# Will this change to a Trainium2 kernel pass its check?

The kernel runs 3 model parts in a row (swinl, fnetl, tinyllama) on the 8 cores of one Trainium2 chip. It is written with Tile and Bass and kept as a source tree under src/, which a build step joins into one file. The check builds it, runs it in the instruction-level simulator with the race detector on, and compares the outputs with a reference. The source before the change passes.

## The change

~~~diff
--- a/src/common/arena.py
+++ b/src/common/arena.py
@@ -3,11 +3,12 @@
     "const": 7680,
     "w_in": 24576,
     "w_o": 9216,
-    "w_mlp1": 73728,
+    "w_mlp1": 9216,
     "w_dft": 32768,
     "w_mlp2": 16384,
+    "w_l3": 69632,
     "x1": 25600,
-    "x2": 22880,
+    "x2": 17760,
 }
 class Arena:
     def __init__(self, nc):
--- a/src/fnetl/first_norm.py
+++ b/src/fnetl/first_norm.py
@@ -9,6 +9,6 @@
     k.at["x1b"] = done
     k.give([done], 4)
     k.at["x1f"] = k.dve.mark(nc.vector.scalar_tensor_tensor(out=t["x1f"][:], in0=t["t1"][:], scalar=t["mv3"][:, 3:4], in1=t["b_a0"][:], op0=OP.mult, op1=OP.add))
-def send(k, a, blocks):
-    rows.send(k, f"x1g{a}", k.t["x1g"], k.t["x1b"], a, blocks, k.at["x1b"])
+def send(k, a, blocks, *after):
+    rows.send(k, f"x1g{a}", k.t["x1g"], k.t["x1b"], a, blocks, k.at["x1b"], *after)
 
--- a/src/fnetl/fourier.py
+++ b/src/fnetl/fourier.py
@@ -3,29 +3,30 @@
     nc, t = k.nc, k.t
     k.take(bank)
     k.pe.wait(k.at[f"xg{n}"], k.at["tT"])
-    out = k.arena.bank(bank)[:, :256].rearrange("p (m c) -> p m c", c=128)
-    for m in range(2):
-        f = 2 * n + m
+    out = k.arena.bank(bank)[:, :384].rearrange("p (m c) -> p m c", c=128)
+    for m in range(3):
+        f = 3 * n + m
         for a in range(3):
             inst = nc.tensor.matmul(out[:, m, :], lhsT=t["xg"][:, a, 128 * f : 128 * f + 128], rhs=t["tT"][:, a].rearrange("p j c -> p (j c)"), start=a == 0, stop=a == 2)
     lane.wait(k.pe.mark(inst))
-    k.at[f"pq{n}"] = copy(k, lane, t["pq"][:, 2 * n : 2 * n + 2].rearrange("p m j c -> p m (j c)"), out)
+    k.at[f"pq{n}"] = copy(k, lane, t["pq"][:, 3 * n : 3 * n + 3].rearrange("p m j c -> p m (j c)"), out)
     k.give([k.at[f"pq{n}"]], bank)
 def residual(k):
     nc, t = k.nc, k.t
     k.take(4)
-    k.pe.wait(k.at["y0_2"])
+    k.pe.wait(k.at["y0c1"])
     y = k.arena.bank(4)
     own, y0 = t["ident"][:, 80:128], t["y0"]
     nc.tensor.matmul(y[0:48, :], lhsT=own, rhs=y0[:, 0:512], start=True, stop=False, skip_group_check=True)
     nc.tensor.matmul(y[64:112, 0:256], lhsT=own, rhs=y0[:, 512:768], start=True, stop=False, skip_group_check=True)
-    nc.tensor.matmul(y[64:112, 256:512], lhsT=own, rhs=y0[:, 0:256], start=False, stop=False, skip_group_check=True)
+    inst = nc.tensor.matmul(y[64:112, 256:512], lhsT=own, rhs=y0[:, 0:256], start=False, stop=False, skip_group_check=True)
+    k.at["y0_read"] = k.pe.mark(inst)
 def channels(k):
     nc, t = k.nc, k.t
     y = k.arena.bank(4)
     for j, name in enumerate(("cos_d", "sin_d")):
         for kt in range(8):
-            k.pe.wait(k.at[f"{name}{kt // 4}"], k.at[f"pq{kt % 6 // 2}"])
+            k.pe.wait(k.at[f"{name}{kt // 4}"], k.at[f"pq{kt % 6 // 3}"])
             for h in range(2):
                 inst = nc.tensor.matmul(
                     y[64 * h : 64 * h + 64, :],
--- a/src/fnetl/mlp.py
+++ b/src/fnetl/mlp.py
@@ -32,7 +32,12 @@
         lane.wait(last[n])
         done.append(copy(k, lane, t["part2"][:, a, 512 * n : 512 * n + 512], k.arena.bank(b0 + n)))
         k.give([done[n]], b0 + n)
-    k.exchange.send(f"red2_{a}", t["red2"][:, a, :], t["part2"][:, a, :], *done, rearrange="R (S b) f -> S (R b) f")
+    k.at[f"part2_{a}"] = done
+    if a == 2:
+        send(k, a)
+def send(k, a, *after):
+    t = k.t
+    k.exchange.send(f"red2_{a}", t["red2"][:, a, :], t["part2"][:, a, :], k.at[f"part2_{a}"], *after, rearrange="R (S b) f -> S (R b) f")
 def second_norm(k, blocks, out, banks):
     nc, t = k.nc, k.t
     b, b_stats = banks
--- a/src/fnetl/plan.py
+++ b/src/fnetl/plan.py
@@ -6,10 +6,11 @@
     ("w_dn2", "w_mlp2", 8192, [128, 4, 1024], BF16),
     ("rows2", "w_mlp2", 0, [1, 4, 1024], BF16),
     ("t_rows", "w_mlp2", 8192, [48, 2, 384], BF16),
-    ("g_a0", "x2", 18432, [128, 512], BF16),
-    ("b_a0", "x2", 19456, [128, 512], BF16),
-    ("g_b0", "x2", 20480, [128, 512], BF16),
-    ("b_b0", "x2", 21504, [128, 512], BF16),
+    ("g_a0", "x2", 12288, [128, 512], BF16),
+    ("b_a0", "x2", 13312, [128, 512], BF16),
+    ("g_b0", "x2", 14336, [128, 512], BF16),
+    ("b_b0", "x2", 15360, [128, 512], BF16),
+    ("y1r", "x2", 16384, [128, 512], BF16),
     ("b_up2b", "const", 5280, [128, 4], BF16),
     ("b_up2", "const", 5312, [128, 4], F32),
     ("st3", "const", 5344, [128, 6], F32),
@@ -17,15 +18,14 @@
     ("tT", "w_o", 0, [128, 3, 2, 64], BF16),
     ("pq", "w_o", 768, [128, 6, 2, 64], BF16),
     ("b_dn2", "w_o", 2304, [1, 1024], BF16),
-    ("xT", "w_in", 0, [128, 8, 3, 128], BF16),
-    ("hid2", "w_in", 6144, [128, 4, 3, 128], BF16),
-    ("part2", "w_in", 9216, [128, 3, 1024], BF16),
-    ("x1f", "w_in", 15360, [128, 512], F32),
-    ("t1", "w_in", 17408, [128, 512], F32),
-    ("x1b", "w_in", 19456, [128, 512], BF16),
-    ("y1c", "w_in", 21248, [128, 512], BF16),
-    ("y1r", "w_in", 22272, [128, 512], BF16),
-    ("x1g", "x2", 0, [128, 3, 1024], BF16),
+    ("x1f", "w_o", 4352, [128, 512], F32),
+    ("x1b", "w_o", 6400, [128, 512], BF16),
+    ("y1c", "w_o", 7424, [128, 512], BF16),
+    ("t1", "w_in", 19200, [128, 512], F32),
+    ("x1g", "w_l3", 45056, [128, 3, 1024], BF16),
+    ("xT", "w_dft", 0, [128, 8, 3, 128], BF16),
+    ("hid2", "w_dft", 6144, [128, 4, 3, 128], BF16),
+    ("part2", "w_dft", 9216, [128, 3, 1024], BF16),
     ("red2", "x1", 7680, [128, 3, 1024], BF16),
     ("y1g", "x1", 13824, [128, 3, 1024], BF16),
 ]
--- a/src/schedule.py
+++ b/src/schedule.py
@@ -51,12 +51,12 @@
     k.stream.until("w_o")
     fnetl_loads.small(k)
     tiny_loads.small(k)
-    k.stream.until("w_up1_3")
+    k.stream.until("cos_d1")
     consts.windows(k)
     fnetl_loads.tables(k)
+    k.at["y0_zero"] = k.pool.mark(nc.gpsimd.memset(t["y0"][:], 0.0))
     attention.run(k)
     nc.scalar.preload_act_table(ACT.Gelu_apprx_tanh)
-    k.stream.until("sin_d1", k.at["mix2"])
     oproj.begin(k)
     mix.transpose(k, 0, 7)
     oproj.add(k, 0)
@@ -65,58 +65,78 @@
     tables.spread(k, (2, 3, 5, 6))
     mix.transpose(k, 2, 7)
     oproj.add(k, 2)
+    k.stream.until("sin_d0", k.at["mix_got2"])
     ln_in.more_columns(k)
-    k.pe.wait(k.at["w_up1_0"])
-    hot = t["w_up1"][:, 0, :512]
+    k.pe.wait(k.at["w_up1"])
+    hot = t["w_up1"][:].rearrange("p k c -> p (k c)")[:, :512]
     warm(k, 6, 7, hot)
     ln_mid.normalize(k)
     ln_mid.transposed(k)
+    ln_mid.send(k, "c")
     consts.pairs(k)
+    fnetl_loads.bias_row(k, k.at["x1_1"])
+    ln_mid.send(k, "d", k.at["h2cg"])
     tables.transpose(k)
-    mlp.up(k, (4, 5, 6, 0))
-    fnetl_loads.bias_row(k, k.at["x1_1"])
-    mlp.down(k, (1, 2, 3))
-    k.stream.until("w_gate0", k.at["y0_2"])
+    warm(k, 12, 7, hot)
+    mlp.up(k, "c", (4, 5, 6))
+    k.stream.until("sin_d1", k.at["h2cg"])
+    mlp.down(k, "c", (0, 2, 4), (k.dve, k.act))
+    for i in range(3):
+        mlp.send(k, "c", i)
+    mlp.up(k, "d", (6, 7))
+    k.dve.wait(k.at["y0_zero"])
+    mlp.finish(k, "c", 0, ((64, 128),))
     fourier.residual(k)
+    mlp.down(k, "d", (6, 2), (k.act, k.act))
+    warm(k, 4, 5, hot)
     fourier.positions(k, 0, 5, k.dve)
     fourier.positions(k, 1, 6, k.act)
-    warm(k, 6, 7, t["w_dn1"][:, 0, :])
-    fourier.positions(k, 2, 5, k.dve)
+    k.stream.until("w_gate0", k.at["xg1"])
+    ln_mid.send(k, "e", k.at["xg1"])
+    for i in range(2):
+        mlp.send(k, "d", i)
     fourier.channels(k)
     first_norm.run(k)
+    mlp.up(k, "e", (6, 7, 0))
+    mlp.down(k, "e", (6, 0, 2), (k.act, k.act))
     first_norm.send(k, 2, 1)
     k.stream.until("w_gate1", k.at["x1b"])
-    warm(k, 8, 7, t["cos_d"][:, 0, :])
     rows.transpose(k, 2, "x1g2", (2, 3))
+    first_norm.send(k, 0, 2, k.at["x1g2_1"])
     mlp2.up(k, 2, 3, (0, 1, 6, 5))
-    first_norm.send(k, 0, 2)
     mlp2.down(k, 2, 2, 4, (k.dve, k.act))
-    k.stream.until("w_up32", k.at["hid2_2_3"])
     for a in range(2):
         rows.transpose(k, a, "x1g0", (2, 3))
+    k.stream.until("w_up32", k.at["hid2_2_3"])
     mlp2.up(k, 0, 2, (6, 7))
+    for i in range(3):
+        mlp.send(k, "e", i, k.at["red2_2"])
     done = mlp2.second_norm(k, (2,), t["y1c"][:], (0, 1))
     k.at["y1c_own"] = done
     rows.send(k, "y1c", t["y1g"], t["y1c"], 2, 1, done)
-    k.stream.until("w_dn3_3", done)
+    k.stream.until("w_dn3_3", done, k.at["xT1_1"])
     mlp2.down(k, 0, 0, 6, (k.act, k.act))
     mlp2.down(k, 1, 0, 6, (k.act, k.act))
+    for a in range(2):
+        mlp2.send(k, a, k.at["y1c_1"])
     inputs.gain(k)
     inputs.transposed(k)
     inputs.scale(k)
     gate_up.matmuls(k, 0)
     gate_up.silu(k, 0)
+    mlp.finish(k, "d", 6, ((0, 32),), k.at["y0_read"])
+    mlp.finish(k, "e", 6, ((32, 64), (64, 80)), k.at["y0_read"])
+    mlp.send_rest(k, k.at["y0d1"], k.at["y0e1"])
     done = mlp2.second_norm(k, (0, 1), t["y1r"][:], (6, 7))
     rows.send(k, "y1r", t["y1g"], t["y1r"], 0, 2, done)
     gate_up.matmuls(k, 1)
     gate_up.silu(k, 1)
-    mlp.send_rest(k, k.at["hid3_1"])
     gate_up.transpose(k, 0)
     down.first_half(k)
     gate_up.transpose(k, 1)
     down.second_half(k)
+    seen(k, "outs0", *(k.at[n] for n in ("y0ng", "xg0", "xg1")))
     seen(k, "outs1", *(k.at[n] for n in ("y1c_0", "y1c_1", "y1r_0", "y1r_1")))
-    seen(k, "outs0", *(k.at[n] for n in ("y0ng", "xg0", "xg1", "xg2")))
     down.finish(k)
     seen(k, "outs2", *(k.at[f"y2g_{n}"] for n in range(4)))
 
--- a/src/shards.py
+++ b/src/shards.py
@@ -11,6 +11,9 @@
         "swinl_w_v": (None, HALF),
         "swinl_b_v": (HALF,),
         "swinl_pos_bias": (HALF, None),
+        "swinl_w_up": (None, ALL),
+        "swinl_b_up": (ALL,),
+        "swinl_w_down": (ALL, None),
         "fnetl_w_m0up": (None, ALL),
         "fnetl_b_m0up": (ALL,),
         "fnetl_w_m0down": (ALL, None),
--- a/src/swinl/config.py
+++ b/src/swinl/config.py
@@ -1,9 +1,8 @@
 D, HEADS, HD = 768, 12, 32
 SCALE = 0.176776695
 EPS = 1e-5
-HIDDEN_TILES = 24
-OUT_CHUNKS = 3
-CHUNK = D // OUT_CHUNKS
+HIDDEN_TILES = 3
+BATCHES = {"c": (5, 8), "d": (0, 2), "e": (2, 5)}
 VW = 33
 COLS = {"g_a": 0, "b_a": 6, "g_m": 12, "b_m": 18, "b_up": 24}
 ROWS = {"b_q": 48, "b_k": 51}
--- a/src/swinl/ln_in.py
+++ b/src/swinl/ln_in.py
@@ -14,7 +14,7 @@
     k.give([k.at["cols_in"]], 2)
 def more_columns(k):
     k.dve.wait(k.at["colb"])
-    k.at["cols"] = k.dve.mark(k.nc.vector.tensor_copy(k.t["cols"][:, 12:48], k.t["colb"][:, 12:48]))
+    k.at["cols"] = k.dve.mark(k.nc.vector.tensor_copy(k.t["cols"][:, 12:27], k.t["colb"][:, 12:27]))
 def col(k, name, i):
     c = COL[name] + i
     return k.t["cols"][:, c : c + 1]
--- a/src/swinl/ln_mid.py
+++ b/src/swinl/ln_mid.py
@@ -1,6 +1,6 @@
 from src.common import norm
 from src.common.types import ACT, BF16, OP
-from src.swinl.config import EPS
+from src.swinl.config import BATCHES, EPS
 from src.swinl.ln_in import col
 def normalize(k):
     nc, t = k.nc, k.t
@@ -31,10 +31,15 @@
             inst = nc.tensor.transpose(pt[:, j, :], xn[:, kt, :], t["ident"][:])
         (k.dve, k.act)[half].wait(k.pe.mark(inst), k.at["cols"])
         banks.append(pt)
-    for j in range(3):
-        a = k.dve.mark(nc.vector.tensor_scalar(out=t["h2T"][:, j, :], in0=banks[0][:, j, :], scalar1=col(k, "g_m", j), scalar2=col(k, "b_m", j), op0=OP.mult, op1=OP.add))
-        b = k.act.mark(nc.scalar.activation(t["h2T"][:, 3 + j, :], banks[1][:, j, :], ACT.Identity, bias=col(k, "b_m", 3 + j), scale=col(k, "g_m", 3 + j)))
-        k.at[f"h2T{j}"], k.at[f"h2T{3 + j}"] = a, b
+    for batch, (lo, hi) in BATCHES.items():
+        for j in range(3):
+            src, dst = [b[:, j, 16 * lo : 16 * hi] for b in banks], t["h2" + batch]
+            a = k.dve.mark(nc.vector.tensor_scalar(out=dst[:, j, :], in0=src[0], scalar1=col(k, "g_m", j), scalar2=col(k, "b_m", j), op0=OP.mult, op1=OP.add))
+            b = k.act.mark(nc.scalar.activation(dst[:, 3 + j, :], src[1], ACT.Identity, bias=col(k, "b_m", 3 + j), scale=col(k, "g_m", 3 + j)))
+        k.at["h2" + batch] = [a, b]
     k.give([a], 2)
     k.give([b], 3)
+def send(k, batch, *after):
+    src, dst = k.t["h2" + batch][:].rearrange("p k c -> p (k c)"), k.t[f"h2{batch}g"][:].rearrange("p r k c -> p r (k c)")
+    k.exchange.send(f"h2{batch}g", dst, src, k.at["h2" + batch], *after, repeat="R p c -> S p R c")
 
--- a/src/swinl/loads.py
+++ b/src/swinl/loads.py
@@ -13,9 +13,7 @@
         src = bass.AP(pb.tensor, pb.offset + 2047 * i + 768, [[1, 32], [4 * 2047, 3], [1, 480]])
         out.append((f"vtab{i}", t["vtab"][32 * i : 32 * i + 32, :, :], src))
     out += [("w_v", t["w_v"][:], runs(ins["swinl_w_v"])), ("w_o", t["w_o"][:], tiled(ins["swinl_w_o"]))]
-    up, down = runs(ins["swinl_w_up"]), runs(ins["swinl_w_down"])
-    out += [(f"w_up1_{i}", t["w_up1"][:, i : i + 1, :], up[:, i : i + 1, :]) for i in range(6)]
-    return out + [(f"w_dn1_{i}", t["w_dn1"][:, 6 * i : 6 * i + 6, :], down[:, 6 * i : 6 * i + 6, :]) for i in range(4)]
+    return out + [("w_up1", t["w_up1"][:], runs(ins["swinl_w_up"])), ("w_dn1", t["w_dn1"][:], runs(ins["swinl_w_down"]))]
 def small(k):
     t, ins = k.t, k.ins
     rows = [(t["rows"][3 * i : 3 * i + 3, :], ins["swinl_" + n].rearrange("(k p) -> k p", p=128)) for i, n in enumerate(ROWS)]
--- a/src/swinl/mlp.py
+++ b/src/swinl/mlp.py
@@ -1,36 +1,60 @@
+from src.common.lanes import copy
 from src.common.types import ACT, OP
-from src.swinl.config import CHUNK, HIDDEN_TILES, OUT_CHUNKS
+from src.swinl.config import BATCHES, HIDDEN_TILES
 from src.swinl.ln_in import col
-from src.swinl.qkv import ORDER
-def up(k, banks):
+def up(k, batch, banks):
     nc, t = k.nc, k.t
+    lo, hi = BATCHES[batch]
+    blocks = hi - lo
     w = t["w_up1"][:].rearrange("p k (c m) -> p k m c", m=HIDDEN_TILES)
+    k.pe.wait(k.at[f"h2{batch}g"], k.at["w_up1"])
     for m in range(HIDDEN_TILES):
         b = banks[m % len(banks)]
         k.take(b)
-        out = k.arena.bank(b)[:, :128]
-        for i, kt in enumerate(ORDER):
-            k.pe.wait(k.at[f"h2T{kt}"], k.at[f"w_up1_{kt}"])
-            inst = nc.tensor.matmul(out, lhsT=w[:, kt, m, :], rhs=t["h2T"][:, kt, :], start=i == 0, stop=i == 5)
+        out = k.arena.bank(b)[:, : 128 * blocks]
+        for kt in range(6):
+            inst = nc.tensor.matmul(out, lhsT=w[:, kt, m, :], rhs=t[f"h2{batch}g"][:, :, kt, :], start=kt == 0, stop=kt == 5)
         k.act.wait(k.pe.mark(inst))
-        k.at[f"hid1_{m}"] = k.act.mark(nc.scalar.activation(t["hid1"][:, m, :], out, ACT.Gelu_apprx_tanh, bias=col(k, "b_up", m)))
-        k.give([k.at[f"hid1_{m}"]], b)
-def down(k, banks):
+        dst = t["hid" + batch][:, m].rearrange("p a (r b) -> p r a b", b=16)
+        src = out.rearrange("p (r a b) -> p r a b", a=blocks, b=16)
+        k.at[f"hid{batch}{m}"] = k.act.mark(nc.scalar.activation(dst, src, ACT.Gelu_apprx_tanh, bias=col(k, "b_up", m)))
+        k.give([k.at[f"hid{batch}{m}"]], b)
+def down(k, batch, banks, lanes):
     nc, t = k.nc, k.t
-    for n in range(OUT_CHUNKS):
-        b, c = banks[n], slice(CHUNK * n, CHUNK * n + CHUNK)
-        k.take(b)
-        out = k.arena.bank(b)[:, :CHUNK]
+    k.pe.wait(k.at["w_dn1"], *(k.at[f"hid{batch}{m}"] for m in range(HIDDEN_TILES)))
+    lo, hi = BATCHES[batch]
+    for i in range(hi - lo):
+        done, b0 = [], banks[i % len(banks)]
+        k.take(b0, b0 + 1)
+        for n, lane in enumerate(lanes):
+            out = k.arena.bank(b0 + n)[:, :384]
+            for m in range(HIDDEN_TILES):
+                inst = nc.tensor.matmul(out, lhsT=t["hid" + batch][:, m, i, :], rhs=t["w_dn1"][:, m, 384 * n : 384 * n + 384], start=m == 0, stop=m == 2)
+            lane.wait(k.pe.mark(inst))
+            done.append(copy(k, lane, t["part" + batch][:, i, 384 * n : 384 * n + 384], out))
+            k.give([done[n]], b0 + n)
+        k.at[f"part{batch}{i}"] = done
+def send(k, batch, i, *after):
+    dst, src = (k.t[name + batch][:, i, :] for name in ("red", "part"))
+    k.exchange.send(f"red{batch}{i}", dst, src, k.at[f"part{batch}{i}"], *after, rearrange="R (S b) f -> S (R b) f")
+def finish(k, batch, b0, rows, *after):
+    nc, t = k.nc, k.t
+    lo, hi = BATCHES[batch]
+    k.take(b0, b0 + 1)
+    for n in range(2):
+        c, out = slice(384 * n, 384 * n + 384), k.arena.bank(b0 + n)[:, :384]
         nc.tensor.matmul(out, lhsT=t["ones"][:], rhs=t["b_dn1"][:, c], start=True, stop=False)
-        for m in range(HIDDEN_TILES):
-            k.pe.wait(k.at[f"hid1_{m}"], k.at[f"w_dn1_{m // 6}"])
-            inst = nc.tensor.matmul(out, lhsT=t["hid1"][:, m, :], rhs=t["w_dn1"][:, m, c], start=False, stop=m == HIDDEN_TILES - 1)
-        k.at["down1"] = k.pe.mark(inst)
-        k.dve.wait(k.at["down1"], k.at["x1s1"])
-        done = k.dve.mark(nc.vector.tensor_tensor(out=t["y0"][:, c], in0=out, in1=t["x1"][:, c], op=OP.add))
-        k.give([done], b)
-        k.at[f"y0_{n}"] = done
-        k.exchange.send(f"xg{n}", t["xg"][:, :, c], t["y0"][80:128, c], done, repeat="R (a b) f -> S (R b) a f", sizes={"a": 3})
+        for g in range(lo, hi):
+            k.pe.wait(k.at[f"red{batch}{g - lo}"])
+            at = 128 - 16 * g
+            inst = nc.tensor.matmul(out, lhsT=t["wsel"][:, at : at + 128], rhs=t["red" + batch][:, g - lo, c], start=False, stop=g == hi - 1)
+        k.dve.wait(k.pe.mark(inst), k.at["x1s1"], *after)
+        for r0, r1 in rows:
+            done = k.dve.mark(nc.vector.tensor_tensor(out=t["y0"][r0:r1, c], in0=out[r0:r1, :], in1=t["x1"][r0:r1, c], op=OP.add))
+        k.give([done], b0 + n)
+        k.at[f"y0{batch}{n}"] = done
+        if batch == "c":
+            k.exchange.send(f"xg{n}", t["xg"][:, :, c], t["y0"][80:128, c], done, repeat="R (a b) f -> S (R b) a f", sizes={"a": 3})
 def send_rest(k, *after):
     k.exchange.send("y0ng", k.t["y0ng"][:], k.t["y0"][:80, :], *after, repeat="R (g b) f -> S (R b) g f", sizes={"g": 5})
 
--- a/src/swinl/plan.py
+++ b/src/swinl/plan.py
@@ -5,8 +5,8 @@
     ("w_v", "w_in", 9216, [128, 6, 384], BF16),
     ("vtab", "w_in", 13824, [128, 3, 480], BF16),
     ("w_o", "w_o", 0, [128, 6, 768], BF16),
-    ("w_up1", "w_mlp1", 0, [128, 6, 3072], BF16),
-    ("w_dn1", "w_mlp1", 36864, [128, 24, 768], BF16),
+    ("w_up1", "w_mlp1", 0, [128, 6, 384], BF16),
+    ("w_dn1", "w_mlp1", 4608, [128, 3, 768], BF16),
     ("colb", "const", 1152, [128, 48], BF16),
     ("rows", "const", 1248, [6, 128], BF16),
     ("cols", "const", 1504, [128, 60], F32),
@@ -33,10 +33,23 @@
     ("b_v", "x1", 24128, [1, 384], BF16),
     ("x1", "x2", 0, [128, 768], F32),
     ("xn2", "x2", 3072, [128, 768], BF16),
-    ("h2T", "x2", 4608, [128, 6, 128], BF16),
-    ("hid1", "x2", 6144, [128, 24, 128], BF16),
-    ("y0", "x2", 12288, [128, 768], BF16),
-    ("xg", "x2", 13824, [128, 3, 768], BF16),
+    ("y0", "x2", 4608, [128, 768], BF16),
+    ("h2c", "x2", 6144, [128, 6, 48], BF16),
+    ("h2d", "x2", 6720, [128, 6, 32], BF16),
+    ("h2e", "x2", 7104, [128, 6, 48], BF16),
+    ("h2cg", "w_l3", 45056, [128, 8, 6, 48], BF16),
+    ("hidc", "w_l3", 49664, [128, 3, 3, 128], BF16),
+    ("partc", "w_l3", 51968, [128, 3, 768], BF16),
+    ("redc", "w_l3", 56576, [128, 3, 768], BF16),
+    ("h2dg", "w_l3", 61184, [128, 8, 6, 32], BF16),
+    ("hidd", "w_l3", 64256, [128, 3, 2, 128], BF16),
+    ("partd", "w_l3", 65792, [128, 2, 768], BF16),
+    ("h2eg", "w_in", 0, [128, 8, 6, 48], BF16),
+    ("hide", "w_in", 4608, [128, 3, 3, 128], BF16),
+    ("parte", "w_in", 6912, [128, 3, 768], BF16),
+    ("rede", "w_in", 11520, [128, 3, 768], BF16),
+    ("redd", "w_in", 16128, [128, 2, 768], BF16),
+    ("xg", "x2", 7680, [128, 3, 768], BF16),
     ("y0ng", "x1", 0, [128, 5, 768], BF16),
 ]
 
--- a/src/tinyllama/plan.py
+++ b/src/tinyllama/plan.py
@@ -1,20 +1,20 @@
 from src.common.types import BF16, F32
 PLAN = [
-    ("w_gate", "w_mlp1", 0, [128, 16, 704], BF16),
-    ("w_up3", "w_mlp1", 22528, [128, 16, 704], BF16),
-    ("w_dn3", "w_mlp1", 45056, [128, 6, 2048], BF16),
+    ("w_gate", "w_l3", 0, [128, 16, 704], BF16),
+    ("w_up3", "w_l3", 22528, [128, 16, 704], BF16),
+    ("w_dn3", "w_l3", 45056, [128, 6, 2048], BF16),
     ("g_colb", "const", 7168, [128, 16], BF16),
     ("g_col", "const", 7424, [128, 16], F32),
     ("ms", "const", 7488, [128, 8], F32),
-    ("hT3", "w_dft", 0, [128, 16, 128], BF16),
-    ("th", "w_dft", 4096, [128, 704], F32),
-    ("gated", "w_dft", 6912, [128, 704], F32),
-    ("hid3", "w_dft", 9728, [128, 704], BF16),
-    ("hidT3", "w_dft", 11136, [128, 6, 128], BF16),
-    ("part3", "w_dft", 12672, [128, 2048], BF16),
-    ("red3", "w_dft", 16768, [128, 2048], BF16),
-    ("y2", "w_dft", 20864, [128, 512], BF16),
-    ("square", "w_dft", 21888, [128, 1024], BF16),
+    ("hT3", "w_dft", 15360, [128, 16, 128], BF16),
+    ("th", "w_dft", 19456, [128, 704], F32),
+    ("gated", "w_dft", 22272, [128, 704], F32),
+    ("hid3", "w_dft", 25088, [128, 704], BF16),
+    ("hidT3", "w_dft", 26496, [128, 6, 128], BF16),
+    ("part3", "w_dft", 28032, [128, 2048], BF16),
+    ("red3", "w_in", 0, [128, 2048], BF16),
+    ("y2", "w_in", 21248, [128, 512], BF16),
+    ("square", "w_in", 22272, [128, 1024], BF16),
     ("y2g", "x1", 19968, [128, 2048], BF16),
 ]
 
~~~

## Review

The diff adds sends through k.exchange.send, gives several sends new ordering arguments, and reorders k.stream.until in src/schedule.py. Where are the exchange, the stream, and the take, give and wait helpers defined, and which places in src use the exchange and the stream?

~~~text
$ grep -rnE 'exchange|stream\b|def (take|give|until|send|wait|mark)|class ' src
src/swinl/mix.py:13:    k.exchange.send(f"mix_got{m}", t["mix_got"][:, m], t["mix"][:, m], k.at[f"mix{m}"], rearrange="R (S b) i c -> S (R b) i c")
src/swinl/mlp.py:33:        k.exchange.send(f"xg{n}", t["xg"][:, :, c], t["y0"][80:128, c], done, repeat="R (a b) f -> S (R b) a f", sizes={"a": 3})
src/swinl/mlp.py:34:def send_rest(k, *after):
src/swinl/mlp.py:35:    k.exchange.send("y0ng", k.t["y0ng"][:], k.t["y0"][:80, :], *after, repeat="R (g b) f -> S (R b) g f", sizes={"g": 5})
src/swinl/loads.py:7:def stream(k):
src/schedule.py:36:    for loads in (swinl_loads.stream(k), fnetl_loads.stream(k), tiny_loads.stream_gate_up(k), tiny_loads.stream_down(k)):
src/schedule.py:37:        k.stream.add(loads)
src/schedule.py:39:    k.stream.until("w_v")
src/schedule.py:49:    k.exchange.send("x_got", t["x_got"][:], t["xw"][:], k.at["x0"], k.at["x1"], rearrange="R (S b) h f -> S (R b) h f")
src/schedule.py:51:    k.stream.until("w_o")
src/schedule.py:54:    k.stream.until("w_up1_3")
src/schedule.py:59:    k.stream.until("sin_d1", k.at["mix2"])
src/schedule.py:79:    k.stream.until("w_gate0", k.at["y0_2"])
src/schedule.py:88:    k.stream.until("w_gate1", k.at["x1b"])
src/schedule.py:94:    k.stream.until("w_up32", k.at["hid2_2_3"])
src/schedule.py:101:    k.stream.until("w_dn3_3", done)
src/common/arena.py:12:class Arena:
src/common/stream.py:3:class Stream:
src/common/stream.py:17:    def until(self, last, *after):
src/common/stream.py:32:class Side:
src/common/lanes.py:1:class Lane:
src/common/lanes.py:4:    def mark(self, inst):
src/common/lanes.py:8:    def wait(self, *marks):
src/common/exchange.py:1:class Exchange:
src/common/exchange.py:4:    def send(self, name, dst, src, *after, **form):
src/common/kernel.py:2:from src.common.exchange import Exchange
src/common/kernel.py:4:from src.common.stream import Side, Stream
src/common/kernel.py:5:class Kernel:
src/common/kernel.py:14:        self.stream, self.exchange = Stream(self), Exchange(self)
src/common/kernel.py:19:    def take(self, *banks):
src/common/kernel.py:22:    def give(self, marks, *banks):
src/tinyllama/down.py:25:        k.exchange.send(f"red3_{n}", t["red3"][:, c], t["part3"][:, c], done, rearrange="R (S b) f -> S (R b) f")
src/tinyllama/down.py:41:        k.exchange.send(f"y2g_{n}", t["y2g"][:, 512 * n : 512 * n + 512], t["y2"][32 * n : 32 * n + 16, :], done, repeat="R b f -> S (R b) f")
src/build.py:43:class Module:
src/build.py:112:            self.edit(n.lineno, line.index(n.name.encode(), line.index(b"class " if isinstance(n, ast.ClassDef) else b"def ", n.col_offset) + 4), n.name, self.prefix + n.name)
src/fnetl/mlp.py:35:    k.exchange.send(f"red2_{a}", t["red2"][:, a, :], t["part2"][:, a, :], *done, rearrange="R (S b) f -> S (R b) f")
src/fnetl/rows.py:3:def send(k, name, dst, src, a, blocks, *after):
src/fnetl/rows.py:7:        k.exchange.send(f"{name}_{h}", out, src[lo : lo + n, :], *after, repeat="R (a b) f -> S (R b) a f", sizes={"a": blocks})
src/fnetl/loads.py:4:def stream(k):
src/fnetl/first_norm.py:12:def send(k, a, blocks):
~~~

The list placed Exchange.send at src/common/exchange.py:4, Stream.until at src/common/stream.py:17 and take and give at src/common/kernel.py:19 and 22. Since the diff adds later arguments to the sends and splits them over three batches, how does Exchange.send choose its queue, its semaphore and the count a reader waits for?

~~~text
$ cat -n src/common/exchange.py | sed -n '1,60p'
1	class Exchange:
2	    def __init__(self, k):
3	        self.k, self.n = k, 0
4	    def send(self, name, dst, src, *after, **form):
5	        k, tc = self.k, self.k.tc
6	        got, sent = tc.alloc_semaphore(f"got_{self.n}", fresh=True), tc.alloc_semaphore(f"sent_{self.n}")
7	        self.n += 1
8	        k.pool.wait(*after)
9	        i = k.nc.gpsimd.remote_dma_broadcast_einops(dst, src, remote_sem=got, local_sem=sent, **form)
10	        k.at[name] = got, i.ins.remote_sem_inc()
11	        k.sent.append((sent, k.nc.gpsimd.remote_dma_broadcast_local_sem_inc))
12	        return k.sent[-1]
~~~

Exchange.send at lines 4-12 gives each send its own pair of semaphores, makes the pool lane wait on the later arguments and issues on gpsimd, so sends queue in program order; how the sent semaphores are consumed is not shown. From src/common/stream.py:17 in the list: what does Stream.until wait for before a weight load, and which engine issues it?

~~~text
$ cat -n src/common/stream.py | sed -n '1,60p'
1	RING = 8
2	PIECE = 4096
3	class Stream:
4	    def __init__(self, k):
5	        self.k, self.n, self.queue = k, 0, []
6	        self.ring = [k.tc.alloc_semaphore(f"load_{i}") for i in range(RING)]
7	    def add(self, loads):
8	        for name, dst, src in loads:
9	            rows = dst.shape[1] if len(dst.shape) == 3 else 1
10	            step = rows
11	            while step > 1 and 2 * step * dst.shape[-1] > PIECE:
12	                step = -(-step // 2)
13	            for lo in range(0, rows, step):
14	                hi = min(lo + step, rows)
15	                part = (dst, src) if rows == 1 else (dst[:, lo:hi, :], src[:, lo:hi, :])
16	                self.queue.append((name if hi == rows else None, *part))
17	    def until(self, last, *after):
18	        k = self.k
19	        k.sp.wait(*after)
20	        while True:
21	            name, dst, src = self.queue.pop(0)
22	            i, turn = self.n % RING, self.n // RING
23	            self.n += 1
24	            if turn:
25	                k.sp.wait((self.ring[i], 16 * turn))
26	            k.nc.sync.dma_start(out=dst, in_=src).then_inc(self.ring[i], 16)
27	            self.pieces = getattr(self, "pieces", []) + [(self.ring[i], 16 * (turn + 1))]
28	            if name:
29	                k.at[name], self.pieces = self.pieces, []
30	            if name == last:
31	                return
32	class Side:
33	    def __init__(self, k, lane, name):
34	        self.k, self.lane, self.name, self.n = k, lane, name, 0
35	    def load(self, parts, *after):
36	        sem = self.k.tc.alloc_semaphore(f"{self.name}_{self.n}")
37	        self.n += 1
38	        self.lane.wait(*after)
39	        for dst, src in parts:
40	            self.lane.e.dma_start(out=dst, in_=src).then_inc(sem, 16)
41	        return sem, 16 * len(parts)
~~~

The first look placed the helper class Kernel at src/common/kernel.py:5, with take at line 19 and give at line 22. For bank and send hazards in the diff: what do take and give order, and what happens to the list k.sent that Exchange.send fills?

~~~text
$ cat -n src/common/kernel.py | sed -n '1,60p'
1	from src.common.arena import Arena
2	from src.common.exchange import Exchange
3	from src.common.lanes import Lane
4	from src.common.stream import Side, Stream
5	class Kernel:
6	    def __init__(self, tc, ins):
7	        self.tc, self.nc, self.ins = tc, tc.nc, ins
8	        nc = tc.nc
9	        self.pe, self.act, self.dve = Lane(tc, nc.tensor, "pe"), Lane(tc, nc.scalar, "act"), Lane(tc, nc.vector, "dve")
10	        self.pool, self.sp = Lane(tc, nc.gpsimd, "pool"), Lane(tc, nc.sync, "sp")
11	        self.arena = Arena(nc)
12	        self.t, self.at, self.sent = {}, {}, []
13	        self.bank_free = {b: () for b in range(8)}
14	        self.stream, self.exchange = Stream(self), Exchange(self)
15	        self.act_side, self.pool_side, self.sp_side = Side(self, self.act, "aside"), Side(self, self.pool, "pside"), Side(self, self.sp, "sside")
16	    def put(self, plan):
17	        for name, zone, offset, shape, dtype in plan:
18	            self.t[name] = self.arena.put(name, zone, offset, shape, dtype)
19	    def take(self, *banks):
20	        for b in banks:
21	            self.pe.wait(*self.bank_free[b])
22	    def give(self, marks, *banks):
23	        for b in banks:
24	            self.bank_free[b] = tuple(marks)
25	    def close(self, done, early):
26	        for sem, n in self.sent:
27	            self.pool.wait((sem, n))
28	        self.pool.mark(self.nc.gpsimd.memset(self.t["tiny"][:, 2:3], 0.0))
29	        for name in early:
30	            for other in self.arena.aliases(name):
31	                early = {**early, other: early[name]}
32	        rest = [t[:] for n, t in self.t.items() if n not in early]
33	        for lane in (self.pe, self.act, self.dve, self.pool):
34	            done[lane.sem, lane.n] = list(rest)
35	        for name, (sem, n) in early.items():
36	            done.setdefault((sem, n), []).append(self.t[name][:])
~~~

Stream.until waits on sp, then issues loads with ring counts; Kernel.close alone in this file waits on the sent counts, so a source such as partd may be reloaded earlier. Hazards: w_dn3 over partd, cos_d loaded before mix2, early y0 and g_a0 over attention tiles, red3 over h2eg, banks, semaphores. Which tiles lie in the changed zones?

~~~text
$ grep -rnE '^    \("\w+", "(x2|w_in|w_dft|w_o|x1|w_mlp1)", ' src
src/swinl/plan.py:3:    ("w_q", "w_in", 0, [128, 6, 384], BF16),
src/swinl/plan.py:4:    ("w_k", "w_in", 4608, [128, 6, 384], BF16),
src/swinl/plan.py:5:    ("w_v", "w_in", 9216, [128, 6, 384], BF16),
src/swinl/plan.py:6:    ("vtab", "w_in", 13824, [128, 3, 480], BF16),
src/swinl/plan.py:7:    ("w_o", "w_o", 0, [128, 6, 768], BF16),
src/swinl/plan.py:8:    ("w_up1", "w_mlp1", 0, [128, 6, 3072], BF16),
src/swinl/plan.py:9:    ("w_dn1", "w_mlp1", 36864, [128, 24, 768], BF16),
src/swinl/plan.py:21:    ("xw", "w_in", 16704, [128, 2, 768], BF16),
src/swinl/plan.py:22:    ("p", "w_in", 19776, [128, 2, 4, 256], BF16),
src/swinl/plan.py:23:    ("xn", "x1", 0, [128, 2, 768], BF16),
src/swinl/plan.py:24:    ("hT", "x1", 3072, [128, 6, 256], BF16),
src/swinl/plan.py:25:    ("qT", "x1", 6144, [128, 3, 256], BF16),
src/swinl/plan.py:26:    ("kT", "x1", 7680, [128, 3, 256], BF16),
src/swinl/plan.py:27:    ("v", "x1", 9216, [128, 2, 12, 33], BF16),
src/swinl/plan.py:28:    ("pT", "x1", 10816, [128, 2, 8, 128], BF16),
src/swinl/plan.py:29:    ("mix", "x1", 14912, [128, 3, 2, 128], BF16),
src/swinl/plan.py:30:    ("mix_got", "x1", 17984, [128, 3, 2, 128], BF16),
src/swinl/plan.py:31:    ("mixT", "x1", 19520, [128, 2, 3, 4, 32], BF16),
src/swinl/plan.py:32:    ("x_got", "x1", 21056, [128, 2, 768], BF16),
src/swinl/plan.py:33:    ("b_v", "x1", 24128, [1, 384], BF16),
src/swinl/plan.py:34:    ("x1", "x2", 0, [128, 768], F32),
src/swinl/plan.py:35:    ("xn2", "x2", 3072, [128, 768], BF16),
src/swinl/plan.py:36:    ("h2T", "x2", 4608, [128, 6, 128], BF16),
src/swinl/plan.py:37:    ("hid1", "x2", 6144, [128, 24, 128], BF16),
src/swinl/plan.py:38:    ("y0", "x2", 12288, [128, 768], BF16),
src/swinl/plan.py:39:    ("xg", "x2", 13824, [128, 3, 768], BF16),
src/swinl/plan.py:40:    ("y0ng", "x1", 0, [128, 5, 768], BF16),
src/tinyllama/plan.py:3:    ("w_gate", "w_mlp1", 0, [128, 16, 704], BF16),
src/tinyllama/plan.py:4:    ("w_up3", "w_mlp1", 22528, [128, 16, 704], BF16),
src/tinyllama/plan.py:5:    ("w_dn3", "w_mlp1", 45056, [128, 6, 2048], BF16),
src/tinyllama/plan.py:9:    ("hT3", "w_dft", 0, [128, 16, 128], BF16),
src/tinyllama/plan.py:10:    ("th", "w_dft", 4096, [128, 704], F32),
src/tinyllama/plan.py:11:    ("gated", "w_dft", 6912, [128, 704], F32),
src/tinyllama/plan.py:12:    ("hid3", "w_dft", 9728, [128, 704], BF16),
src/tinyllama/plan.py:13:    ("hidT3", "w_dft", 11136, [128, 6, 128], BF16),
src/tinyllama/plan.py:14:    ("part3", "w_dft", 12672, [128, 2048], BF16),
src/tinyllama/plan.py:15:    ("red3", "w_dft", 16768, [128, 2048], BF16),
src/tinyllama/plan.py:16:    ("y2", "w_dft", 20864, [128, 512], BF16),
src/tinyllama/plan.py:17:    ("square", "w_dft", 21888, [128, 1024], BF16),
src/tinyllama/plan.py:18:    ("y2g", "x1", 19968, [128, 2048], BF16),
(60 lines in all)
~~~

The 40 printed lines put no swinl attention tile in x2 (plan.py lists x1 there first) and xw and p in w_in; the printed part ends before fnetl's plan, so w_dft stays open. From the diff's schedule hunks: in what order did each engine run the loads, sends and bank users before the change, and where are the windows made?

~~~text
$ cat -n src/schedule.py | sed -n '32,110p'
32	    k.dve.wait(*marks)
33	    k.at[name] = k.dve.then(k.nc.vector.tensor_copy(k.t["tiny"][:, 1:2], k.t["tiny"][:, 0:1]))
34	def body(k):
35	    nc, t = k.nc, k.t
36	    for loads in (swinl_loads.stream(k), fnetl_loads.stream(k), tiny_loads.stream_gate_up(k), tiny_loads.stream_down(k)):
37	        k.stream.add(loads)
38	    swinl_loads.small(k)
39	    k.stream.until("w_v")
40	    nc.scalar.preload_act_table(ACT.Exp)
41	    consts.first(k)
42	    k.pe.wait(k.at["ident"])
43	    warm(k, 46, 7, t["ident"], 128)
44	    ln_in.normalize(k)
45	    ln_in.columns(k)
46	    warm(k, 8, 7, t["ident"], 128)
47	    consts.reversal(k)
48	    k.at["v_ones"] = k.pool.mark(nc.gpsimd.memset(t["v"][:, :, :, 32:33], 1.0))
49	    k.exchange.send("x_got", t["x_got"][:], t["xw"][:], k.at["x0"], k.at["x1"], rearrange="R (S b) h f -> S (R b) h f")
50	    ln_in.transposed(k)
51	    k.stream.until("w_o")
52	    fnetl_loads.small(k)
53	    tiny_loads.small(k)
54	    k.stream.until("w_up1_3")
55	    consts.windows(k)
56	    fnetl_loads.tables(k)
57	    attention.run(k)
58	    nc.scalar.preload_act_table(ACT.Gelu_apprx_tanh)
59	    k.stream.until("sin_d1", k.at["mix2"])
60	    oproj.begin(k)
61	    mix.transpose(k, 0, 7)
62	    oproj.add(k, 0)
63	    mix.transpose(k, 1, 4)
64	    oproj.add(k, 1)
65	    tables.spread(k, (2, 3, 5, 6))
66	    mix.transpose(k, 2, 7)
67	    oproj.add(k, 2)
68	    ln_in.more_columns(k)
69	    k.pe.wait(k.at["w_up1_0"])
70	    hot = t["w_up1"][:, 0, :512]
71	    warm(k, 6, 7, hot)
72	    ln_mid.normalize(k)
73	    ln_mid.transposed(k)
74	    consts.pairs(k)
75	    tables.transpose(k)
76	    mlp.up(k, (4, 5, 6, 0))
77	    fnetl_loads.bias_row(k, k.at["x1_1"])
78	    mlp.down(k, (1, 2, 3))
79	    k.stream.until("w_gate0", k.at["y0_2"])
80	    fourier.residual(k)
81	    fourier.positions(k, 0, 5, k.dve)
82	    fourier.positions(k, 1, 6, k.act)
83	    warm(k, 6, 7, t["w_dn1"][:, 0, :])
84	    fourier.positions(k, 2, 5, k.dve)
85	    fourier.channels(k)
86	    first_norm.run(k)
87	    first_norm.send(k, 2, 1)
88	    k.stream.until("w_gate1", k.at["x1b"])
89	    warm(k, 8, 7, t["cos_d"][:, 0, :])
90	    rows.transpose(k, 2, "x1g2", (2, 3))
91	    mlp2.up(k, 2, 3, (0, 1, 6, 5))
92	    first_norm.send(k, 0, 2)
93	    mlp2.down(k, 2, 2, 4, (k.dve, k.act))
94	    k.stream.until("w_up32", k.at["hid2_2_3"])
95	    for a in range(2):
96	        rows.transpose(k, a, "x1g0", (2, 3))
97	    mlp2.up(k, 0, 2, (6, 7))
98	    done = mlp2.second_norm(k, (2,), t["y1c"][:], (0, 1))
99	    k.at["y1c_own"] = done
100	    rows.send(k, "y1c", t["y1g"], t["y1c"], 2, 1, done)
101	    k.stream.until("w_dn3_3", done)
102	    mlp2.down(k, 0, 0, 6, (k.act, k.act))
103	    mlp2.down(k, 1, 0, 6, (k.act, k.act))
104	    inputs.gain(k)
105	    inputs.transposed(k)
106	    inputs.scale(k)
107	    gate_up.matmuls(k, 0)
108	    gate_up.silu(k, 0)
109	    done = mlp2.second_norm(k, (0, 1), t["y1r"][:], (6, 7))
110	    rows.send(k, "y1r", t["y1g"], t["y1r"], 0, 2, done)
~~~

Schedule line 101 loads w_dn3 after the norm of block 2 alone, and the diff adds xT1_1 there; the windows come from consts.windows at 55, and the place that makes g_a0 is not shown. Since redd is first awaited later, in finish: what do the pages say on the order of remote DMA reads of their source against later sends and overwrites?

~~~text
$ grep -rnE '(remote_dma|remote DMA|broadcast|local_sem).*(order|queue|race|read|source|fresh|local|complete|wait)|FIFO|same queue|happens.before' docs
(library or docs, not printed)
~~~

For a DMA that depends on an earlier one, line 427 of the DMA page asks the engine that issues the later DMA to await the earlier one's semaphore first, and says that a shared queue or engine does not replace this; line 319 of the Tile page says that tc.strict_bb_all_engine_barrier() does not wait until a send with local_sem has ended. Following w_dn3_3 in the diff: which rows and partitions do the stream loads write, and in what order?

~~~text
$ grep -rnE . src/tinyllama/loads.py
1:from src.swinl.loads import tiled
2:def stream_down(k):
3:    t, src, out = k.t, k.ins["tinyllama_w_down"], []
4:    for i, (lo, hi) in enumerate(((0, 2), (2, 4), (4, 5))):
5:        out.append((f"w_dn3_{i}", t["w_dn3"][:, lo:hi, :], tiled(src[128 * lo : 128 * hi, :])))
6:    return out + [("w_dn3_3", t["w_dn3"][:64, 5, :], src[640:, :])]
7:def stream_gate_up(k):
8:    t, ins, out = k.t, k.ins, []
9:    for i in range(4):
10:        for name, src in (("w_gate", "tinyllama_w_gate"), ("w_up3", "tinyllama_w_up")):
11:            rows = ins[src][:, :].rearrange("(h p k) n -> h p k n", h=2, p=128)[i // 2, :, 4 * (i % 2) : 4 * (i % 2) + 4, :]
12:            out.append((f"{name}{i}", t[name][:, 4 * i : 4 * i + 4, :], rows))
13:    return out
14:def small(k):
15:    src = k.ins["tinyllama_g_m"].rearrange("(h p k) -> p h k", h=2, p=128)
16:    k.at["g_colb"] = k.sp_side.load([(k.t["g_colb"][:].rearrange("p (h k) -> p h k", h=2), src)])
~~~

Loads.py line 6 writes w_dn3 row 5 on partitions 0 to 63, bytes 65536 to 69632 of w_l3, which covers partd at 65792 to 68864. Since partd is a send's source with a local_sem, does the Tile page show that Tile itself orders a later overwrite of that source?

~~~text
$ grep -rnE 'local_sem|fresh=|remote_sem_inc' docs/trainium-docs/programming-models/02-tile.md
(library or docs, not printed)
~~~

Line 319 of that page, on tc.strict_bb_all_engine_barrier() and a send with local_sem, names TileCollectiveContext in concourse/tile.py; it does not show whether an overwrite is ordered. What do the lines that mention local_sem in lib/concourse/tile.py and its neighbours say about overwriting a send's source?

~~~text
$ grep -rnE 'local_sem.*(wait|source|src|read|overwrit|reuse|order|dep|until|done|before)|(overwrit|source|src|reuse).*local_sem|class TileCollectiveContext' lib/concourse
(library or docs, not printed)
~~~

The grep pointed to lib/concourse/open_sends.py lines 2 and 654 and to tile.py lines 603 to 752. For the reload of partd by w_dn3_3: which writes does this file treat as unsafe?

~~~text
$ cat -n lib/concourse/open_sends.py | sed -n '1,50p'
(library or docs, not printed)
~~~

Open_sends.py lines 1-6 concern a descriptor-ring reset while a send is open and do not show protection for an SBUF source; whether more sends cause a reset stays open. The earlier grep pointed to tile.py lines 738 to 752 on sources of local_sem sends. Does Tile order w_dn3_3's overwrite behind partd's reads, or must a wait on that count do so?

~~~text
$ cat -n lib/concourse/tile.py | sed -n '722,764p'
(library or docs, not printed)
~~~

Tile.py lines 737-745 describe wait_inc: on a local_sem slot it declares the count that this core's own sends add once they have read their sources, and where those sources are listed in acquire_for_writing, writes of them that come later on this core are held back for it; they do not show an automatic wait in this kernel's raw waits. Stream.until waits on done and xT1_1, and Kernel.close holds the wait on sent. Open and unread: wsel and b_up setup, ring resets, semaphore supply. Does the changed kernel race on partd?

## Verdict

1. The change splits swinl's MLP over the cores and puts some of its buffers under w_dn3: partd occupies bytes 65792 to 68864 of w_l3. tinyllama/loads.py:6 writes w_dn3 row 5, partitions 0-63, bytes 65536 to 69632.
2. Before, the x2 MLP had no partial sums to send, and w_dn3 lay over w_dn1, a PE operand read before y0.
3. h2cg, hidc, h2dg, hidd and x1g are PE operands that precede xT1_1 in PE program order. partc's sends to peers are covered through redc, finish c, xg and x1b.
4. partd is read by the redd sends. exchange.py:6-11 gives each a sent semaphore, awaited in Kernel.close (kernel.py:26-27). Peers await redd in finish d, placed after the w_dn3 load. stream.py:19 waits on done (red2_2) and xT1_1 (x1g0), neither of which follows from redd. No wait on sent stands before the load.
5. y0 reuse is guarded by y0_read; red3 over h2eg follows each peer's finish e, which needs rede. The zone list shows no swinl tile in w_dft and no attention tile in x2, so early cos_d and the moved gains are likely safe.
6. wsel, b_up, semaphore supply and ring resets stay open, weighed lower. The w_dn3_3 write against the redd send's read of partd weighs most: likely a data race.

Forecast: data race.

## The check

~~~text
tile_stack_swinl_fnetl_tinyllama.py: 37 modules, 1283 lines
E   concourse.bass_interp.WorkerRaceCondition: Worker process crashed during simulation: 1 (exit code 1), 2 (exit code 1), 3 (exit code 1), 4 (exit code 1), 5 (exit code 1), 6 (exit code 1), 7 (exit code 1), 8 (exit code 1)
E   Worker 1 raised bass_rust.RaceCondition: Single-core race (core 0)
E   WRITE(timed_kernel/w_dn3_185) without proper synchronization with prior op READ(timed_kernel/partd_147) that updates sent_12 to 16, but this WRITE only waited on sent_12 >= 0. The prior op reads the source of core 0's remote-DMA group 12: 8 of 8 directions arrived; core 0 semaphore 144: arrival value 2, this WRITE is ordered after 0; core 1 semaphore 144: arrival value 8, this WRITE is ordered after 0; core 4 semaphore 144: arrival value 8, this WRITE is ordered after 0; core 2 semaphore 144: arrival value 8, this WRITE is ordered after 0; core 3 semaphore 144: arrival value 8, this WRITE is ordered after 0; core 6 semaphore 144: arrival value 8, this WRITE is ordered after 0; core 7 semaphore 144: arrival value 8, this WRITE is ordered after 0; core 5 semaphore 144: arrival value 8, this WRITE is ordered after 0 (semaphore values counted in increments since the start of the program). The current op is SDMA packets on HWDGE queue of SP (qSPDynamicHW) engines 0,1,2,3,4,5,6,7,8,9,10,11,12,13,14,15 (#59 on engine 0).
E   Prior Instruction I-1167 :  PL RemoteDMABroadcastHostgenTriggerAnt wait:S[act_lane]>=52 out=[dt.bfloat16@timed_kernel/redd_152_set:[[1536, 128], [1, 768]]] in=[dt.bfloat16@timed_kernel/partd_147_set:[[1536, 128], [1, 768]]] contiguous_bytes=1536 remote_sem=144 remote_sem_name=got_12 local_sem_update=SyncUpdate(sync_type='semaphore', id=145, ant_name='sent_12', update_mode='sem-add-imm', update_value=16, update_reg=None) src_stride_d=4194304 src_stride_i=262144 src_stride_j=0 dst_stride_s=4194304 dst_stride_i=262144 dst_stride_j=0 dim_i=16 dim_j=1 dst_shared=False cce=0 cce_dtype=0 replica_group_size=8 port_peer_only=False  layer=timed_kernel
E   Current Instruction I-1527 :  SP DMACopy wait:S[load_4]>=96 out=[dt.bfloat16@timed_kernel/w_dn3_185_set+10240:[[12288, 64], [1, 2048]]] in=[dt.bfloat16@tinyllama_w_down_set+1310720:[[2048, 64], [1, 2048]]] queue=qSPDynamicHW mode=Copy oob_is_err=True cce_op=AluOpType.bypass single_packet=False ant_dge_precooked=False  update:S[load_4]+=16 layer=timed_kernel
E   Prior READ AP: PhysicalAccessPattern(ap=[[1536, 16], [1, 768]], offset=0, dtype=dt.bfloat16, dynamic_ap_info=None, memref='timed_kernel/partd_147', memsetref='timed_kernel/partd_147_set', shape_register=None, bass_ap=None)
E   Current WRITE AP: PhysicalAccessPattern(ap=[[12288, 64], [1, 2048]], offset=10240, dtype=dt.bfloat16, dynamic_ap_info=None, memref='timed_kernel/w_dn3_185', memsetref='timed_kernel/w_dn3_185_set', shape_register=None, bass_ap=None)
E   Shadow view of prior READ:891
E   Shadow view of current WRITE:1261
E   Prior Instruction Traceback:
E     File "test_sim_stack_swinl_fnetl_tinyllama.py", line 1161, in test_tile_stack_swinl_fnetl_tinyllama
E       _rtest()
E     File "test_sim_stack_swinl_fnetl_tinyllama.py", line 867, in test_tile_stack_swinl_fnetl_tinyllama
E       _ret = tile_stack_swinl_fnetl_tinyllama_kernel(tc, ins, outs)
E     File "src/main.py:6, in tile_stack_swinl_fnetl_tinyllama_kernel
E       schedule__run(tc, ins, outs)
E     File "src/schedule.py:24, in schedule__run
E       schedule__body(k)
E     File "src/schedule.py:97, in schedule__body
E       swinl_mlp__send(k, "d", i)
E     File "src/swinl/mlp.py:39, in swinl_mlp__send
E       k.exchange.send(f"red{batch}{i}", dst, src, k.at[f"part{batch}{i}"], *after, rearrange="R (S b) f -> S (R b) f")
E     File "src/common/exchange.py:9, in send
E       i = k.nc.gpsimd.remote_dma_broadcast_einops(dst, src, remote_sem=got, local_sem=sent, **form)
E     File "concourse/bass.py", line 830, in remote_dma_broadcast_einops
E   Current Instruction Traceback:
E     File "test_sim_stack_swinl_fnetl_tinyllama.py", line 1161, in test_tile_stack_swinl_fnetl_tinyllama
E       _rtest()
E     File "test_sim_stack_swinl_fnetl_tinyllama.py", line 867, in test_tile_stack_swinl_fnetl_tinyllama
E       _ret = tile_stack_swinl_fnetl_tinyllama_kernel(tc, ins, outs)
E     File "src/main.py:6, in tile_stack_swinl_fnetl_tinyllama_kernel
E       schedule__run(tc, ins, outs)
E     File "src/schedule.py:24, in schedule__run
E       schedule__body(k)
E     File "src/schedule.py:117, in schedule__body
E       k.stream.until("w_dn3_3", done, k.at["xT1_1"])
E     File "src/common/stream.py:26, in until
E       k.nc.sync.dma_start(out=dst, in_=src).then_inc(self.ring[i], 16)
E   caused by RuntimeError: in instruction I-1527: OpDebugInfo(OpDebugInfoData { op_name: None, tensorizer_id: None, filename: Some("tile_stack_swinl_fnetl_tinyllama.py"), lineno: Some(107), bass_funcname: Some("common_stream__Stream.until"), kernel_name: Some("test_tile_stack_swinl_fnetl_tinyllama:timed_kernel"), 
E   (The other workers' errors are in this exception's `raised`, and on stderr.)
1 failed
~~~

## Finding the cause

The check named the forecast race: w_dn3_3's write against the redd send's read of partd, with the write ordered after 0 of sent_12's 16. Exchange.send returns the sent pair at line 12. From Kernel's import of src/common/lanes.py: does Lane.wait accept such a pair, or a list, on any engine?

~~~text
$ grep -rnE . src/common/lanes.py
1:class Lane:
2:    def __init__(self, tc, engine, name):
3:        self.e, self.sem, self.n, self.seen = engine, tc.alloc_semaphore(f"{name}_lane"), 0, {}
4:    def mark(self, inst):
5:        inst.then_inc(self.sem, 1)
6:        self.n += 1
7:        return self.sem, self.n
8:    def wait(self, *marks):
9:        for m in marks:
10:            if isinstance(m, list):
11:                self.wait(*m)
12:                continue
13:            sem, n = m
14:            if self.seen.get(sem.num, 0) < n:
15:                self.e.wait_ge(sem, n)
16:                self.seen[sem.num] = n
17:    def then(self, inst):
18:        m = self.mark(inst)
19:        self.wait(m)
20:        return m
21:def copy(k, lane, dst, src):
22:    return lane.mark(k.nc.scalar.copy(dst, src) if lane is k.act else k.nc.vector.tensor_copy(dst, src))
~~~

The output places the send at src/swinl/mlp.py:39 and the load at src/schedule.py:117. Since a cure there would pass the sent pair of both redd sends to that load, which exact lines stand in the schedule between the redd sends and the w_dn3_3 load?

~~~text
$ cat -n src/schedule.py | sed -n '84,130p'
84	    for i in range(3):
85	        mlp.send(k, "c", i)
86	    mlp.up(k, "d", (6, 7))
87	    k.dve.wait(k.at["y0_zero"])
88	    mlp.finish(k, "c", 0, ((64, 128),))
89	    fourier.residual(k)
90	    mlp.down(k, "d", (6, 2), (k.act, k.act))
91	    warm(k, 4, 5, hot)
92	    fourier.positions(k, 0, 5, k.dve)
93	    fourier.positions(k, 1, 6, k.act)
94	    k.stream.until("w_gate0", k.at["xg1"])
95	    ln_mid.send(k, "e", k.at["xg1"])
96	    for i in range(2):
97	        mlp.send(k, "d", i)
98	    fourier.channels(k)
99	    first_norm.run(k)
100	    mlp.up(k, "e", (6, 7, 0))
101	    mlp.down(k, "e", (6, 0, 2), (k.act, k.act))
102	    first_norm.send(k, 2, 1)
103	    k.stream.until("w_gate1", k.at["x1b"])
104	    rows.transpose(k, 2, "x1g2", (2, 3))
105	    first_norm.send(k, 0, 2, k.at["x1g2_1"])
106	    mlp2.up(k, 2, 3, (0, 1, 6, 5))
107	    mlp2.down(k, 2, 2, 4, (k.dve, k.act))
108	    for a in range(2):
109	        rows.transpose(k, a, "x1g0", (2, 3))
110	    k.stream.until("w_up32", k.at["hid2_2_3"])
111	    mlp2.up(k, 0, 2, (6, 7))
112	    for i in range(3):
113	        mlp.send(k, "e", i, k.at["red2_2"])
114	    done = mlp2.second_norm(k, (2,), t["y1c"][:], (0, 1))
115	    k.at["y1c_own"] = done
116	    rows.send(k, "y1c", t["y1g"], t["y1c"], 2, 1, done)
117	    k.stream.until("w_dn3_3", done, k.at["xT1_1"])
118	    mlp2.down(k, 0, 0, 6, (k.act, k.act))
119	    mlp2.down(k, 1, 0, 6, (k.act, k.act))
120	    for a in range(2):
121	        mlp2.send(k, a, k.at["y1c_1"])
122	    inputs.gain(k)
123	    inputs.transposed(k)
124	    inputs.scale(k)
125	    gate_up.matmuls(k, 0)
126	    gate_up.silu(k, 0)
127	    mlp.finish(k, "d", 6, ((0, 32),), k.at["y0_read"])
128	    mlp.finish(k, "e", 6, ((32, 64), (64, 80)), k.at["y0_read"])
129	    mlp.send_rest(k, k.at["y0d1"], k.at["y0e1"])
130	    done = mlp2.second_norm(k, (0, 1), t["y1r"][:], (6, 7))
~~~

Lanes.py lines 8-16 answer that wait takes (semaphore, count) pairs on any lane, and schedule lines 94-117 show the redd sends at 96-97 with the w_dn3 load at 117 and no wait on their completion between. Does the load pass once sp waits for both redd sends' local counts?

The message names WRITE w_dn3_185 by SP against READ partd_147, the source of the redd send with semaphores got_12 and sent_12: sent_12 rises to 16 and the write is ordered after 0. The change placed partd at byte 65792 of w_l3, under w_dn3's row 5, which starts at byte 65536 (45056 + 20480). src/schedule.py:96-97 issues the redd sends, and line 117 loads w_dn3 after done and xT1_1, neither of which follows from redd's arrival on the peers or from sent. Exchange.send records sent for Kernel.close, and finish for batch d waits on redd at line 127, after the load. The new partd line in src/swinl/plan.py set the race off, as the wait at line 117 was not extended to it.

~~~diff
--- a/src/schedule.py
+++ b/src/schedule.py
@@ -114,7 +114,7 @@
     done = mlp2.second_norm(k, (2,), t["y1c"][:], (0, 1))
     k.at["y1c_own"] = done
     rows.send(k, "y1c", t["y1g"], t["y1c"], 2, 1, done)
-    k.stream.until("w_dn3_3", done, k.at["xT1_1"])
+    k.stream.until("w_dn3_3", done, k.at["xT1_1"], k.at["sentd0"], k.at["sentd1"])
     mlp2.down(k, 0, 0, 6, (k.act, k.act))
     mlp2.down(k, 1, 0, 6, (k.act, k.act))
     for a in range(2):
--- a/src/swinl/mlp.py
+++ b/src/swinl/mlp.py
@@ -36,7 +36,7 @@
         k.at[f"part{batch}{i}"] = done
 def send(k, batch, i, *after):
     dst, src = (k.t[name + batch][:, i, :] for name in ("red", "part"))
-    k.exchange.send(f"red{batch}{i}", dst, src, k.at[f"part{batch}{i}"], *after, rearrange="R (S b) f -> S (R b) f")
+    k.at[f"sent{batch}{i}"] = k.exchange.send(f"red{batch}{i}", dst, src, k.at[f"part{batch}{i}"], *after, rearrange="R (S b) f -> S (R b) f")
 def finish(k, batch, b0, rows, *after):
     nc, t = k.nc, k.t
     lo, hi = BATCHES[batch]
~~~

The SP load of w_dn3 follows 16 on the sent semaphore of both redd sends, so the race on partd should go away. The sends are issued before the load and do not depend on it, so no deadlock is expected, and the check likely passes.

~~~text
tile_stack_swinl_fnetl_tinyllama.py: 37 modules, 1283 lines
Relative error of output 0 in the simulator: 4.184e-03
Relative error of output 1 in the simulator: 5.141e-03
Relative error of output 2 in the simulator: 6.487e-03
1 passed
~~~

The fix was run again with one part left out at a time (lines of the changed kernel):
- src/schedule.py:117: needed; without it: E   concourse.bass_interp.WorkerRaceCondition: Worker process crashed during simulation: 1 (exit code 1), 2 (exit code 1), 3 (exit code 1), 4 (exit code 1), 5 (exit code 1), 6 (exit code 1), 7 (exit c
- src/swinl/mlp.py:39: needed; without it: E   KeyError: 'sentd0'

## Why

The change placed partd in w_l3 at byte 65792 (src/swinl/plan.py), beneath row 5 of w_dn3. The redd sends (src/schedule.py:96-97) read partd, while the load at line 117 waited on done and xT1_1, not on their sent counts. The race detector named the SP write of w_dn3 against the read of partd, ordered after 0 of sent_12's 16. With both sent counts awaited at line 117 the check passed; without that edit a WorkerRaceCondition returned. The runs do not isolate whether one count would suffice. In these runs the load of w_dn3 over partd, a send's source, failed behind done and xT1_1 alone and passed with both sends' sent counts added, whereas before the change w_dn3 lay over w_dn1, a matmul operand, and the check passed.

Read before the verdict: src/common/exchange.py:1-60, src/common/stream.py:1-60, src/common/kernel.py:1-60, src/schedule.py:32-110, lib/concourse/open_sends.py:1-50, lib/concourse/tile.py:722-764.
